# Will this change to a Trainium2 kernel pass its check?

The kernel runs 3 model parts in a row (whispe, codegen350, persimmon) on the 8 cores of one Trainium2 chip. It is written with Tile and Bass and kept as a source tree under src/, which a build step joins into one file. The check builds it, runs it in the instruction-level simulator with the race detector on, and compares the outputs with a reference. The source before the change passes.

## The change

~~~diff
--- a/src/codegen350/order.py
+++ b/src/codegen350/order.py
@@ -10,13 +10,10 @@
     quadnorm.turn(K, 4, 1)
     qkv.project(K, 0, range(1, 3))
     qkv.take(K, 0)
-    fuse.chunk(K, 5)
     qkv.rotate(K, 0)
     qkv.turn_values(K, 0)
     ffn.up(K, 0, 0)
     ffn.gelu(K, 0, 0)
-    for c in (6, 7):
-        fuse.chunk(K, c)
     K.pool.wait_ge(*quadnorm.arrived(K, 4))
     before.deal(K, 2)
     K.pe.wait_ge(K.sem.rq, 2)
@@ -59,6 +56,8 @@
     softmax.piece(K, HEADS, 4, 0, 1)
     pieces(K, 1)
     before_out.add(K, 2)
+    for k in (2, 3, 4):
+        fuse.chunk(K, k)
     K.pool.wait_ge(K.sem.r_p[3][1], exchange.HERE)
     before_out.send(K, 2)
     softmax.values(K, HEADS, 4, 0, 0)
@@ -75,6 +74,8 @@
     next_norm.finish(K)
     ffn.down(K, 0, 1, 0)
     quadnorm.turn(K, 5, 2)
+    for k in (5, 6, 7):
+        fuse.chunk(K, k)
     ffn.down(K, 0, 1, 1)
     for n in range(2):
         ffn.deal(K, 0, n)
--- a/src/persimmon/config.py
+++ b/src/persimmon/config.py
@@ -2,9 +2,10 @@
 from src.whispe.config import LOADS as FIRST
 NAME = "persimmon_"
 CHUNKS, TILES, PIECES = 8, 8, 4
+DOWN = (2, 3, 4, 5, 6, 7, 0, 1)
 BLOCK = 5
 TILE0 = 20
-LOADS = [*(f"wu{c + 8 * f}" for c in range(8) for f in range(2)), *(f"wd{k}{n}" for k in range(8) for n in range(2)), "bd"]
+LOADS = [*(f"wu{c + 8 * f}" for c in range(8) for f in range(2)), *(f"wd{k}{n}" for k in DOWN for n in range(2)), "bd"]
 def load(name):
     return len(FIRST) + len(SECOND) + LOADS.index(name)
 
--- a/src/persimmon/ffn.py
+++ b/src/persimmon/ffn.py
@@ -2,7 +2,7 @@
 from src.common.exchange import HERE, deal_rows
 from src.common.kit import ACT, ALU, halves_first
 from src.common.stream import landed
-from src.persimmon.config import BLOCK, CHUNKS, TILE0, load
+from src.persimmon.config import BLOCK, CHUNKS, DOWN, TILE0, load
 def hid(K):
     return K.mem.hid[:].rearrange("p b m t -> p (b m) t")
 SLOTS = 3
@@ -27,18 +27,18 @@
     K.dve.tensor_tensor(out=halves_first(hid(K)[:, m, :]), in0=split, in1=split, op=ALU.mult).then_inc(S.sq, 1)
 def down_first(K, n, T):
     if (n, T) == (0, 0):
-        K.pe.wait_ge(K.sem.sq, 4)
-        for k in range(4):
+        K.pe.wait_ge(K.sem.sq, 6)
+        for k in DOWN[:4]:
             for half in range(2):
                 K.pe.wait_ge(*landed(K, load(f"wd{k}{half}")))
     ffn.down(K, BLOCK, n, T, terms(K)[:4], stop=False)
 def terms(K):
-    return [(hid(K)[:, k, :], K.mem.wd3[:, k, :]) for k in range(8)]
+    return [(hid(K)[:, k, :], K.mem.wd3[:, k, :]) for k in DOWN]
 def down(K, n, T):
     S, mem = K.sem, K.mem
     if (n, T) == (0, 0):
         K.pe.wait_ge(S.sq, 8)
-        for k in range(4, 8):
+        for k in DOWN[4:]:
             for half in range(2):
                 K.pe.wait_ge(*landed(K, load(f"wd{k}{half}")))
     ffn.down(K, BLOCK, n, T, terms(K)[4:], start=False)
--- a/src/persimmon/fuse.py
+++ b/src/persimmon/fuse.py
@@ -29,6 +29,8 @@
         for s in range(4):
             for g in range(4):
                 c = 4 * s + g
+                if n == 0:
+                    K.pe.wait_ge(*landed(K, load(f"wu{c}")))
                 ins = K.pe.matmul(
                     m.bank(n)[32 * g : 32 * g + 32], lhsT=m.bcol[:, c, :], rhs=m.wu3[:, c, 512 * n : 512 * n + 512], start=s == 0, stop=s == 3
                 )
--- a/src/persimmon/loads.py
+++ b/src/persimmon/loads.py
@@ -1,7 +1,8 @@
 from src.common.exchange import HERE
 from src.common.kit import row
+from src.persimmon.config import DOWN
 FREE = 4
-BEHIND = (("r_h1", 4), ("r_p01", 4), ("r_h3", 4), ("r_h4", 16))
+BEHIND = (("r_h4", 20), ("r_h5", 8))
 def loads(K):
     S, m, w = K.sem, K.mem, lambda n: K.ins["persimmon_" + n]
     wu = w("w_up").rearrange("(f j p u) n -> p (f j) u n", f=2, j=4, u=2)
@@ -9,8 +10,8 @@
     out = [
         *[(m.wu3[:, c], wu[:, c // 2, c % 2]) for low in range(8) for c in (low, low + 8)],
         *[
-            (m.wd3[:, k, cols], wd[:, k, cols], (S.fu, 8) if k < 6 else (S.zp, 3))
-            for k in range(8) for cols in (slice(0, 1024), slice(1024, 2048))
+            (m.wd3[:, k, cols], wd[:, k, cols], (S.fu, 8) if k < 2 else (S.q, 9) if k < 6 else (S.zp, 3))
+            for k in DOWN for cols in (slice(0, 1024), slice(1024, 2048))
         ],
         (m.bd3[:], row(w("b_down")), (S.dn, 12)),
     ]
--- a/src/whispe/order.py
+++ b/src/whispe/order.py
@@ -118,15 +118,12 @@
             tables.turn(K)
         if m == 1:
             quadnorm.turn(K, 3, 0)
-        if m % 2:
-            fuse.chunk(K, 2 + m // 2)
     ffn.down_first(K, 2)
     out.add(K, 1)
     next_norm.read(K, 1)
     pieces(K, 2)
     quadnorm.combine(K, 4)
     next_norm.finish(K, 1)
-    fuse.chunk(K, 4)
 def pieces(K, b):
     for n, T in ffn.PIECES:
         ffn.down(K, b, n, T)
~~~

## Review

The diff moves fuse.chunk calls for chunks 2 to 7 in src/codegen350/order.py and src/whispe/order.py and adds a wait in src/persimmon/fuse.py. This look reads that file from its first line: what does chunk wait for, which tiles does it read and write, and which semaphore does it raise?

~~~text
$ cat -n src/persimmon/fuse.py | sed -n '1,60p'
1	from src.common.kit import ACT, ALU
2	from src.common.stream import landed
3	from src.persimmon.config import load
4	GAIN, BIAS, UP = 8, 16, 4
5	def chunk(K, c):
6	    S, m = K.sem, K.mem
7	    j, u = divmod(c, 2)
8	    K.act.wait_ge(*landed(K, load(f"wu{8 + c}")))
9	    if c >= 2:
10	        K.act.wait_ge(S.fu, c - 1)
11	    tmp = m.tmp3[:, c % 2, :]
12	    K.act.activation(out=tmp, in_=m.wu3[:, 8 + c, :], func=ACT.Copy, scale=m.colb[:, u, GAIN + 4 + j : GAIN + 5 + j]).then_inc(S.fa, 1)
13	    K.dve.wait_ge(*landed(K, load(f"wu{c}")))
14	    if c == 0:
15	        K.dve.wait_ge(S.zp, 3)
16	    K.dve.wait_ge(S.fa, c + 1)
17	    g0 = m.colb[:, u, GAIN + j : GAIN + j + 1]
18	    K.dve.scalar_tensor_tensor(out=m.w3[:, c, :], in0=m.wu3[:, c, :], scalar=g0, in1=tmp, op0=ALU.mult, op1=ALU.add).then_inc(S.fu, 1)
19	def columns(K):
20	    m = K.mem
21	    src = m.colb[:, 0:2, BIAS : BIAS + 8].rearrange("p u r -> p r u").unsqueeze(3).broadcast_to([128, 8, 2, 32])
22	    K.dve.tensor_copy(out=m.bcol[:].rearrange("p (r u) x -> p r u x", u=2), in_=src).then_inc(K.sem.bc, 1)
23	def bias_rows(K):
24	    S, m = K.sem, K.mem
25	    K.pe.wait_ge(S.bc, 1)
26	    K.pe.wait_ge(S.mq, 5)
27	    K.pe.wait_ge(S.ge, 20)
28	    for n in range(2):
29	        for s in range(4):
30	            for g in range(4):
31	                c = 4 * s + g
32	                ins = K.pe.matmul(
33	                    m.bank(n)[32 * g : 32 * g + 32], lhsT=m.bcol[:, c, :], rhs=m.wu3[:, c, 512 * n : 512 * n + 512], start=s == 0, stop=s == 3
34	                )
35	        ins.then_inc(S.br, 1)
36	    for n in range(2):
37	        K.act.wait_ge(S.br, n + 1)
38	        K.act.copy(out=m.brow[:, 512 * n : 512 * n + 512], in_=m.bank(n)).then_inc(S.be, 1)
39	def bias_sum(K):
40	    S, m, out = K.sem, K.mem, K.mem.bank(7)[:, 0:8]
41	    K.pe.wait_ge(S.be, 2)
42	    for t in range(8):
43	        ins = K.pe.matmul(out[:, t : t + 1], lhsT=m.brow[:, 128 * t : 128 * t + 128], rhs=m.ones[:, 0:1], start=True, stop=True)
44	    ins.then_inc(S.bs, 1)
45	    K.dve.wait_ge(S.bs, 1)
46	    up = m.colb[:, 2:4, UP : UP + 4].rearrange("p v r -> p r v")
47	    K.dve.scalar_tensor_tensor(
48	        out=m.bup3[:].rearrange("p (r v) -> p r v", v=2), in0=out.rearrange("p (r v) -> p r v", v=2), scalar=1.0 / 32, in1=up, op0=ALU.mult, op1=ALU.add
49	    ).then_inc(S.bu, 1)
~~~

chunk scales wu3[8+c] into tmp3 on act, then the DVE writes w3[c] and raises fu; PE in bias_rows reads wu3 too. The first hunk of the diff is in src/codegen350/order.py. This look asks where the old chunk calls and bias_rows stand there.

~~~text
$ cat -n src/codegen350/order.py | sed -n '1,80p'
1	from src.codegen350 import ffn, out, qkv
2	from src.codegen350.config import HEADS
3	from src.common import consts, exchange, quadnorm, scores, softmax
4	from src.persimmon import fuse
5	from src.persimmon import norm as next_norm
6	from src.whispe import order as before
7	from src.whispe import out as before_out
8	def layer(K):
9	    qkv.project(K, 0, range(1))
10	    quadnorm.turn(K, 4, 1)
11	    qkv.project(K, 0, range(1, 3))
12	    qkv.take(K, 0)
13	    fuse.chunk(K, 5)
14	    qkv.rotate(K, 0)
15	    qkv.turn_values(K, 0)
16	    ffn.up(K, 0, 0)
17	    ffn.gelu(K, 0, 0)
18	    for c in (6, 7):
19	        fuse.chunk(K, c)
20	    K.pool.wait_ge(*quadnorm.arrived(K, 4))
21	    before.deal(K, 2)
22	    K.pe.wait_ge(K.sem.rq, 2)
23	    K.pe.wait_ge(K.sem.ve, 1)
24	    consts.warm(K, 16, 2)
25	    heads(K, 1)
26	    before_out.send(K, 0)
27	    before_out.send(K, 1)
28	    ffn.up(K, 1, 0)
29	    ffn.gelu(K, 1, 0)
30	    K.pe.wait_ge(K.sem.rr, 4)
31	    K.pe.wait_ge(K.sem.ve, 2)
32	    scores.score_half(K, HEADS, 3, 1, 0)
33	    ffn.up(K, 1, 1)
34	    ffn.gelu(K, 1, 1)
35	    K.act.preload_act_table_set("exp_and_others")
36	    scores.score_half(K, HEADS, 3, 1, 1)
37	    ffn.up(K, 0, 1, tiles=(0,))
38	    scores.maxima_row(K, HEADS, 3, 1)
39	    ffn.up(K, 0, 1, tiles=(1,))
40	    qkv.wait_heads(K)
41	    softmax.piece(K, HEADS, 3, 1, 0)
42	    softmax.piece(K, HEADS, 3, 1, 1)
43	    K.pe.wait_ge(K.sem.ge, 18)
44	    K.pe.wait_ge(K.sem.hs, 5)
45	    scores.score_half(K, HEADS, 4, 0, 0, banks=(0, 6))
46	    softmax.piece(K, HEADS, 3, 1, 2)
47	    softmax.values(K, HEADS, 3, 1, 0)
48	    softmax.piece(K, HEADS, 3, 1, 3)
49	    softmax.values(K, HEADS, 3, 1, 1)
50	    scores.score_half(K, HEADS, 4, 0, 1, banks=(0, 6))
51	    softmax.values(K, HEADS, 3, 1, 2)
52	    softmax.values(K, HEADS, 3, 1, 3)
53	    ffn.mixed(K, 1)
54	    scores.maxima_row(K, HEADS, 4, 0, bank=0)
55	    ffn.down_first(K, 1, range(1))
56	    ffn.turn_mix(K, 1)
57	    ffn.down_first(K, 1, range(1, 2))
58	    softmax.piece(K, HEADS, 4, 0, 0)
59	    softmax.piece(K, HEADS, 4, 0, 1)
60	    pieces(K, 1)
61	    before_out.add(K, 2)
62	    K.pool.wait_ge(K.sem.r_p[3][1], exchange.HERE)
63	    before_out.send(K, 2)
64	    softmax.values(K, HEADS, 4, 0, 0)
65	    softmax.values(K, HEADS, 4, 0, 1)
66	    ffn.mixed(K, 0)
67	    ffn.gelu(K, 0, 1)
68	    ffn.down_first(K, 0)
69	    ffn.turn_mix(K, 0)
70	    out.add(K, 1)
71	    next_norm.read(K)
72	    for T in range(2):
73	        ffn.down(K, 0, 0, T)
74	    quadnorm.combine(K, 5)
75	    next_norm.finish(K)
76	    ffn.down(K, 0, 1, 0)
77	    quadnorm.turn(K, 5, 2)
78	    ffn.down(K, 0, 1, 1)
79	    for n in range(2):
80	        ffn.deal(K, 0, n)
~~~

The lines show chunks 5 to 7 at lines 13 and 19 and no bias_rows up to line 80. The diff moves the wd loads between fu 8, q 9 and zp 3; hazards open are: wd3 or w3 or tmp3 on bytes still live, early hid use, and load order. Where are these tiles and semaphores placed, raised and waited?

~~~text
$ grep -rnE '\b(wu3|wd3|w3|tmp3|hid|bd3|fu|fa|zp|sq)\b|S\.q\b|sem\.q\b|bias_rows|fuse\.' src
src/common/arena.py:17:A2, _ = lay(BASE, ("tmp3", [128, 2, 1024], BF), ("wide", [128, 2, 4, 128], BF))
src/common/arena.py:18:A3, END_A3 = lay(BASE, ("wd3", [128, 8, 2048], BF))
src/common/arena.py:22:    ("w3", [128, 8, 1024], BF),
src/common/arena.py:24:    ("relu3", [128, 4, 256], F32), ("bd3", [1, 2048], BF), ("brow", [128, 1024], BF),
src/common/arena.py:31:D, END_D = lay(END_C, ("wu3", [128, 16, 1024], BF))
src/common/arena.py:47:    ("every", [128, 3, 8, 256], BF), ("hid", [128, 2, 4, 256], BF), ("part", [128, 2, 2, 1024], BF), ("pe", [128, 3, 2, 1024], BF),
src/common/arena.py:52:assert A3["wd3"][2] + 6 * 4096 <= A["wq1"][2]
src/common/ffn.py:12:def gelu(K, t, bias, hid):
src/common/ffn.py:14:    K.act.activation(out=halves_first(hid), in_=slot_of(K, t), func=ACT.Gelu_apprx_tanh, bias=bias).then_inc(K.sem.ge, 1)
src/common/sems.py:6:    mt mg zp zc
src/common/sems.py:12:    sq fa fu bc br be bs bu
src/whispe/order.py:105:            fuse.chunk(K, m // 2)
src/whispe/order.py:114:    fuse.columns(K)
src/whispe/order.py:122:            fuse.chunk(K, 2 + m // 2)
src/whispe/order.py:129:    fuse.chunk(K, 4)
src/whispe/ffn.py:17:            ffn.gelu(K, 4 * b + t, K.mem.colb[:, 2 + t % 2, t // 2 : t // 2 + 1], K.mem.hid[:, b % 2, t, :])
src/whispe/ffn.py:19:    return [(K.mem.hid[:, b % 2, k, :], K.mem.wd1[:, k, :]) for k in range(4)]
src/whispe/qkv.py:22:        ins.then_inc(S.q, 1)
src/whispe/qkv.py:33:    ins.then_inc(S.q, 1)
src/whispe/qkv.py:36:    K.act.wait_ge(S.q, 3 * b + max(x + 1, 2))
src/whispe/oproj.py:40:    ins.then_inc(S.zp, 1)
src/whispe/oproj.py:41:    K.dve.wait_ge(S.zp, b + 1)
src/persimmon/fuse.py:10:        K.act.wait_ge(S.fu, c - 1)
src/persimmon/fuse.py:11:    tmp = m.tmp3[:, c % 2, :]
src/persimmon/fuse.py:12:    K.act.activation(out=tmp, in_=m.wu3[:, 8 + c, :], func=ACT.Copy, scale=m.colb[:, u, GAIN + 4 + j : GAIN + 5 + j]).then_inc(S.fa, 1)
src/persimmon/fuse.py:15:        K.dve.wait_ge(S.zp, 3)
src/persimmon/fuse.py:16:    K.dve.wait_ge(S.fa, c + 1)
src/persimmon/fuse.py:18:    K.dve.scalar_tensor_tensor(out=m.w3[:, c, :], in0=m.wu3[:, c, :], scalar=g0, in1=tmp, op0=ALU.mult, op1=ALU.add).then_inc(S.fu, 1)
src/persimmon/fuse.py:23:def bias_rows(K):
src/persimmon/fuse.py:33:                    m.bank(n)[32 * g : 32 * g + 32], lhsT=m.bcol[:, c, :], rhs=m.wu3[:, c, 512 * n : 512 * n + 512], start=s == 0, stop=s == 3
src/persimmon/order.py:6:    fuse.bias_rows(K)
src/persimmon/order.py:7:    fuse.bias_sum(K)
src/persimmon/ffn.py:6:def hid(K):
src/persimmon/ffn.py:7:    return K.mem.hid[:].rearrange("p b m t -> p (b m) t")
src/persimmon/ffn.py:11:        K.pe.wait_ge(K.sem.fu, CHUNKS)
src/persimmon/ffn.py:13:    ffn.up(K, TILE0 + m, m, K.mem.w3, CHUNKS, lambda c: quadnorm.gathered(K, 2, c))
src/persimmon/ffn.py:20:        K.act.wait_ge(S.sq, m - 3)
src/persimmon/ffn.py:27:    K.dve.tensor_tensor(out=halves_first(hid(K)[:, m, :]), in0=split, in1=split, op=ALU.mult).then_inc(S.sq, 1)
src/persimmon/ffn.py:30:        K.pe.wait_ge(K.sem.sq, 4)
src/persimmon/ffn.py:36:    return [(hid(K)[:, k, :], K.mem.wd3[:, k, :]) for k in range(8)]
(54 lines in all)
~~~

src/common/arena.py lines 17 and 18 put tmp3 (4096 bytes a partition) and wd3 both at BASE, so row k=0 of wd3 covers tmp3 and part of k=1 covers wide. Which other tiles lie under wd3 rows 2 to 7 and under w3 and wu3?

~~~text
$ cat -n src/common/arena.py | sed -n '1,75p'
1	from math import prod
2	from concourse import mybir
3	from src.common.kit import BF, F32
4	BASE, TOP = 16512, 229344
5	def lay(at, *rows):
6	    plan = {}
7	    for name, shape, dtype in rows:
8	        plan[name] = (shape, dtype, at)
9	        at += (prod(shape[1:]) * (4 if dtype == F32 else 2) + 31) // 32 * 32
10	    return plan, at
11	A, END_A = lay(
12	    BASE,
13	    ("x", [128, 6, 1024], BF), ("h1", [128, 8, 768], BF),
14	    ("wq1", [128, 8, 128], BF), ("wk1", [128, 8, 128], BF), ("wv1", [128, 8, 128], BF),
15	    ("bv1", [1, 128], BF), ("bo1", [1, 1024], BF),
16	)
17	A2, _ = lay(BASE, ("tmp3", [128, 2, 1024], BF), ("wide", [128, 2, 4, 128], BF))
18	A3, END_A3 = lay(BASE, ("wd3", [128, 8, 2048], BF))
19	B, END_B = lay(END_A, ("wo1", [128, 8, 1024], BF), ("wu1", [128, 8, 512], BF), ("wd1", [128, 4, 1024], BF))
20	B2, END_B2 = lay(
21	    END_A,
22	    ("w3", [128, 8, 1024], BF),
23	    ("turn_q", [128, 2, 256], BF), ("turn_1", [128, 2, 256], F32), ("turn_2", [128, 2, 256], F32), ("turn_v", [128, 256], BF),
24	    ("relu3", [128, 4, 256], F32), ("bd3", [1, 2048], BF), ("brow", [128, 1024], BF),
25	)
26	C, END_C = lay(
27	    END_B,
28	    ("wq2", [128, 8, 128], BF), ("wk2", [128, 8, 128], BF), ("wv2", [128, 8, 128], BF),
29	    ("wo2", [128, 1024], BF), ("wu2", [128, 8, 512], BF), ("wd2", [128, 4, 1024], BF),
30	)
31	D, END_D = lay(END_C, ("wu3", [128, 16, 1024], BF))
32	E, END_E = lay(
33	    END_D,
34	    ("ident", [128, 128], BF), ("ones", [128, 128], BF), ("sel", [128, 2, 32], BF),
35	    ("quad", [128, 4, 32], F32), ("mask_qk", [128, 128], BF), ("mask_kq", [128, 128], BF),
36	    ("swap", [128, 128], BF), ("s16", [128, 16], F32), ("s32", [128, 32], F32), ("half", [128, 1], F32),
37	    ("veca", [9, 256], BF), ("vecb", [24, 256], BF), ("cola", [128, 4, 9], F32), ("colb", [128, 4, 24], F32),
38	    ("bd12", [33, 1024], BF),
39	    ("vecq", [128, 256], BF), ("spread", [128, 128], BF), ("tableq", [128, 4, 256], BF),
40	    ("cos", [128, 512], BF), ("sin", [128, 512], BF), ("rcos", [128, 4, 16], BF), ("rsin", [128, 4, 16], BF),
41	    ("stat1", [128, 6, 2, 6], F32), ("mv1", [128, 6, 2], F32), ("rstd1", [128, 6], F32),
42	    ("qn", [128, 768], BF), ("kn", [128, 768], BF), ("qa", [128, 2, 768], BF), ("ka", [128, 2, 768], BF), ("v", [128, 6, 2, 65], BF),
43	    ("mcol", [128, 2, 4], BF), ("mpart", [128, 2, 2], BF), ("pT", [128, 4, 2, 256], BF), ("rsum", [128, 4], F32),
44	    ("mix", [128, 5, 2, 128], BF), ("mixT", [128, 2, 256], BF), ("mixg", [32, 3, 8, 128], BF), ("mixgT", [128, 2, 8, 32], BF), ("xq", [128, 3, 256], BF), ("z", [128, 3, 256], F32),
45	    ("stat", [128, 6, 6], F32), ("mv", [128, 6, 2], F32), ("var", [128, 6], F32), ("rstd", [128, 6], F32),
46	    ("cent", [128, 2, 256], F32), ("hq", [128, 2, 256], BF), ("hT", [128, 6, 256], BF),
47	    ("every", [128, 3, 8, 256], BF), ("hid", [128, 2, 4, 256], BF), ("part", [128, 2, 2, 1024], BF), ("pe", [128, 3, 2, 1024], BF),
48	    ("y", [128, 5, 256], BF), ("y3", [128, 4, 128], BF),
49	)
50	E1, _ = lay(E["mixg"][2], ("bcol", [128, 16, 32], BF), ("bup3", [128, 8], F32))
51	PRELUDE = ("s16", "s32")
52	assert A3["wd3"][2] + 6 * 4096 <= A["wq1"][2]
53	assert END_A3 <= END_A and END_B2 <= END_B and END_E <= TOP, (END_A3 - END_A, END_B2 - END_B, END_E - TOP)
54	class Arena:
55	    def __init__(self, nc, stack):
56	        stack.enter_context(nc.sbuf_tensor("arena", [128, TOP - BASE], mybir.dt.uint8))
57	        self.psum = stack.enter_context(nc.psum_tensor("banks", [128, 8 * 512], F32))
58	        self.placed = []
59	        for plan in (A, A2, A3, B, B2, C, D, E, E1):
60	            for name, (shape, dtype, at) in plan.items():
61	                t = nc.alloc_sbuf_tensor_at(name, shape, dtype, offset=at)
62	                setattr(self, name, t)
63	                if name not in PRELUDE:
64	                    self.placed.append(t)
65	    def bank(self, i, n=1):
66	        return self.psum[:, 512 * i : 512 * (i + n)]
~~~

From BASE: x 0-12288, h1 12288-24576, wq1 24576-26624, wk1 to 28672, wv1 to 30720, so wd3 rows 0-2 cover x, rows 3-5 h1, rows 6-7 wq1, wk1, wv1 and biases. Rows 2-5 now go after q 9. Which lines use the load list, BEHIND and FREE, and who issues loads?

~~~text
$ grep -rnE 'BEHIND|FREE|def landed|def loads|r_h[0-9]?\b|\br_h|\.loads\(|import loads|mem\.x\b|m\.x\[|\bh1\b' src
src/schedule.py:2:from src.codegen350 import loads as second_loads
src/schedule.py:8:from src.persimmon import loads as third_loads
src/schedule.py:12:from src.whispe import loads as first_loads
src/schedule.py:20:    whispe_weights = first_loads.loads(K)
src/schedule.py:25:    stream.stream(K, second.load("wq"), second_loads.loads(K))
src/schedule.py:26:    stream.stream(K, third.load("wu0"), third_loads.loads(K))
src/common/outputs.py:2:def landed_rows(K, eng, folds, got):
src/common/arena.py:13:    ("x", [128, 6, 1024], BF), ("h1", [128, 8, 768], BF),
src/common/stream.py:12:def landed(K, k):
src/common/quadnorm.py:49:    gather(K, m.every[:, slot], m.hT[:, q, :], S.r_h[q])
src/common/quadnorm.py:55:    return K.sem.r_h[q], HERE
src/common/sems.py:19:    r_h0 r_h1 r_h2 r_h3 r_h4 r_h5
src/common/sems.py:35:        self.r_h = [getattr(self, f"r_h{q}") for q in range(6)]
src/whispe/norm_in.py:9:        ins = K.dve.bn_stats(out=st[:, g, :], in_=m.x[:, i, 512 * g : 512 * g + 512])
src/whispe/norm_in.py:20:    x = m.x[:, i, :]
src/whispe/norm_in.py:32:        ins = K.pe.transpose(turned(K, b)[:, c, at : at + 128], m.x[:, i, 256 * j + u : 256 * (j + 1) : 2], m.ident[:])
src/whispe/norm_in.py:43:        out, src = m.h1[:, c, block(b)], turned(K, b)[:, c, :]
src/whispe/loads.py:6:    x = lambda i: (m.x[:, i, :], w("x")[128 * i : 128 * i + 128, :])
src/whispe/loads.py:9:def loads(K):
src/whispe/qkv.py:21:            ins = K.pe.matmul(o[:, 256 * x : 256 * x + 256], lhsT=w[:, c, :], rhs=m.h1[:, c, block(b)], start=c == 0, stop=c == 7)
src/whispe/qkv.py:32:            ins = K.pe.matmul(out, lhsT=m.h1[:, c, at : at + 128], rhs=m.wv1[:, c, :], start=False, stop=c == 7)
src/persimmon/loads.py:3:FREE = 4
src/persimmon/loads.py:4:BEHIND = (("r_h1", 4), ("r_p01", 4), ("r_h3", 4), ("r_h4", 16))
src/persimmon/loads.py:5:def loads(K):
src/persimmon/loads.py:17:    at = FREE
src/persimmon/loads.py:18:    for name, count in BEHIND:
src/persimmon/out.py:33:def landed_on(K, eng, n):
src/codegen350/loads.py:2:def loads(K):
~~~

The h1 readers are whispe/qkv.py lines 21 and 32, the x readers whispe/norm_in.py lines 9, 20 and 32; FREE and BEHIND are used only in src/persimmon/loads.py lines 17 and 18. How does that code turn BEHIND counts into waits, and on which positions of the list?

~~~text
$ cat -n src/persimmon/loads.py | sed -n '1,40p'
1	from src.common.exchange import HERE
2	from src.common.kit import row
3	FREE = 4
4	BEHIND = (("r_h1", 4), ("r_p01", 4), ("r_h3", 4), ("r_h4", 16))
5	def loads(K):
6	    S, m, w = K.sem, K.mem, lambda n: K.ins["persimmon_" + n]
7	    wu = w("w_up").rearrange("(f j p u) n -> p (f j) u n", f=2, j=4, u=2)
8	    wd = w("w_down").rearrange("(k p) n -> p k n", p=128)
9	    out = [
10	        *[(m.wu3[:, c], wu[:, c // 2, c % 2]) for low in range(8) for c in (low, low + 8)],
11	        *[
12	            (m.wd3[:, k, cols], wd[:, k, cols], (S.fu, 8) if k < 6 else (S.zp, 3))
13	            for k in range(8) for cols in (slice(0, 1024), slice(1024, 2048))
14	        ],
15	        (m.bd3[:], row(w("b_down")), (S.dn, 12)),
16	    ]
17	    at = FREE
18	    for name, count in BEHIND:
19	        out[at] = (*out[at], (getattr(S, name), HERE))
20	        at += count
21	    return out
~~~

The same grep pointed to landed at src/common/stream.py line 12 and to stream calls in src/schedule.py lines 25 and 26. How are the loads spread over queues, and what does landed(K, k) count for one index of LOADS?

~~~text
$ cat -n src/common/stream.py | sed -n '1,50p'
1	from src.common.sems import RING
2	def stream(K, first, loads, depth=RING):
3	    ring = K.sem.ring
4	    for k, (dst, src, *gates) in enumerate(loads, first):
5	        for gate in gates:
6	            K.sp.wait_ge(*gate)
7	        if k >= RING:
8	            K.sp.wait_ge(ring[k % RING], 16 * (k // RING))
9	        if k >= depth and depth < RING:
10	            K.sp.wait_ge(ring[(k - depth) % RING], 16 * ((k - depth) // RING + 1))
11	        K.sp.dma_start(out=dst, in_=src).then_inc(ring[k % RING], 16)
12	def landed(K, k):
13	    return K.sem.ring[k % RING], 16 * (k // RING + 1)
14	def by_chunk(ap):
15	    return ap.rearrange("(j p u) n -> p j u n", j=4, u=2)
16	def chunked(t):
17	    return t.rearrange("p (j u) n -> p j u n", u=2)
~~~

The new BEHIND adds the r_h4 gate to list position 4 and the r_h5 gate to position 24, and later positions follow in queue order: the new list has wu2 at 4, wd row 2 at 16 and wd row 6 at 24. stream waits on SP in list order. What else runs on SP, who raises r_h by gather, and who waits on q?

~~~text
$ grep -rnE '\bsp\b|SyncE|\bwide\b|def (gather|deal|send|turn|combine|arrived|gathered)\b|HERE =|RING =|gather\(|wu3|S\.q,|sem\.q,|\.fu,|\.fa,' src
src/schedule.py:27:    K.sp.wait_ge(*quadnorm.arrived(K, 5))
src/schedule.py:28:    landed_rows(K, K.sp, (0, 1), K.sem.got0)
src/common/kit.py:10:        self.pe, self.act, self.dve, self.pool, self.sp = nc.tensor, nc.scalar, nc.vector, nc.gpsimd, nc.sync
src/common/outputs.py:12:            K.sp.dma_start(out=out, in_=src[:, :])
src/common/arena.py:17:A2, _ = lay(BASE, ("tmp3", [128, 2, 1024], BF), ("wide", [128, 2, 4, 128], BF))
src/common/arena.py:31:D, END_D = lay(END_C, ("wu3", [128, 16, 1024], BF))
src/common/stream.py:6:            K.sp.wait_ge(*gate)
src/common/stream.py:8:            K.sp.wait_ge(ring[k % RING], 16 * (k // RING))
src/common/stream.py:10:            K.sp.wait_ge(ring[(k - depth) % RING], 16 * ((k - depth) // RING + 1))
src/common/stream.py:11:        K.sp.dma_start(out=dst, in_=src).then_inc(ring[k % RING], 16)
src/common/vectors.py:15:        K.sp.dma_start(out=dst, in_=src).then_inc(K.sem.small, 16)
src/common/quadnorm.py:13:def combine(K, q):
src/common/quadnorm.py:39:def turn(K, q, slot):
src/common/quadnorm.py:49:    gather(K, m.every[:, slot], m.hT[:, q, :], S.r_h[q])
src/common/quadnorm.py:50:def gathered(K, slot, c):
src/common/quadnorm.py:54:def arrived(K, q):
src/common/ffn.py:34:def deal(K, i, n, dst, src, arrival, sent):
src/common/exchange.py:11:def gather(K, dst, src, arrival):
src/common/sems.py:1:RING = 8
src/whispe/norm_in.py:24:def turn(K, i):
src/whispe/order.py:133:def deal(K, b):
src/whispe/ffn.py:36:def deal(K, b, n):
src/whispe/loads.py:18:    pid = K.sp.partition_id()
src/whispe/qkv.py:22:        ins.then_inc(S.q, 1)
src/whispe/qkv.py:33:    ins.then_inc(S.q, 1)
src/whispe/qkv.py:36:    K.act.wait_ge(S.q, 3 * b + max(x + 1, 2))
src/whispe/out.py:7:def send(K, b):
src/whispe/oproj.py:12:def turn(K, b):
src/persimmon/fuse.py:10:        K.act.wait_ge(S.fu, c - 1)
src/persimmon/fuse.py:12:    K.act.activation(out=tmp, in_=m.wu3[:, 8 + c, :], func=ACT.Copy, scale=m.colb[:, u, GAIN + 4 + j : GAIN + 5 + j]).then_inc(S.fa, 1)
src/persimmon/fuse.py:16:    K.dve.wait_ge(S.fa, c + 1)
src/persimmon/fuse.py:18:    K.dve.scalar_tensor_tensor(out=m.w3[:, c, :], in0=m.wu3[:, c, :], scalar=g0, in1=tmp, op0=ALU.mult, op1=ALU.add).then_inc(S.fu, 1)
src/persimmon/fuse.py:33:                    m.bank(n)[32 * g : 32 * g + 32], lhsT=m.bcol[:, c, :], rhs=m.wu3[:, c, 512 * n : 512 * n + 512], start=s == 0, stop=s == 3
src/persimmon/ffn.py:11:        K.pe.wait_ge(K.sem.fu, CHUNKS)
src/persimmon/loads.py:10:        *[(m.wu3[:, c], wu[:, c // 2, c % 2]) for low in range(8) for c in (low, low + 8)],
src/persimmon/loads.py:12:            (m.wd3[:, k, cols], wd[:, k, cols], (S.fu, 8) if k < 6 else (S.zp, 3))
src/persimmon/out.py:27:def send(K, n):
src/codegen350/config.py:7:LOADS = "wq wk wv wo wu0 wu1 wu2 wu3 wd0 wd1 wd2 wd3".split()
src/codegen350/tables.py:9:        K.pool.memset(m.wide[:, x], 1.0 - x).then_inc(S.t2, 1)
src/codegen350/tables.py:13:                ins = K.pool.tensor_copy(out=m.wide[:, x, :, 64 * h + e : 64 * h + 32 : 2], in_=raw[:])
(47 lines in all)
~~~

Open is where chunks 0 and 1 stand, and what chunks 2 to 4 stood between. The diff edits src/whispe/order.py near line 118: what runs on either side of the removed chunks?

~~~text
$ cat -n src/whispe/order.py | sed -n '70,140p'
70	                oproj.project(K, 0)
71	        softmax.values(K, HEADS, b, b, 4)
72	        if b == 2:
73	            quadnorm.combine(K, 0)
74	            oproj.finish(K, 0)
75	        softmax.values(K, HEADS, b, b, 5)
76	        if b == 0:
77	            exchange.wait_hello(K)
78	        oproj.deal_mix(K, b)
79	def blocks(K):
80	    quadnorm.turn(K, 0, 0)
81	    oproj.turn(K, 1)
82	    oproj.project(K, 1)
83	    K.pe.wait_ge(K.sem.tq4, 2)
84	    consts.warm(K, 14, 0)
85	    quadnorm.combine(K, 1)
86	    oproj.finish(K, 1)
87	    consts.warm(K, 36, 0)
88	    for m in range(4):
89	        ffn.up(K, 0, m)
90	        if m == 1:
91	            quadnorm.turn(K, 1, 1)
92	            oproj.turn(K, 2)
93	        if m == 2:
94	            oproj.project(K, 2)
95	    ffn.down_first(K, 0)
96	    quadnorm.combine(K, 2)
97	    oproj.finish(K, 2)
98	    pieces(K, 0)
99	    deal(K, 0)
100	    for m in range(4):
101	        ffn.up(K, 1, m)
102	        if m == 0:
103	            quadnorm.turn(K, 2, 2)
104	        if m % 2:
105	            fuse.chunk(K, m // 2)
106	    tables.widen(K)
107	    ffn.down_first(K, 1)
108	    out.add(K, 0)
109	    next_norm.read(K, 0)
110	    pieces(K, 1)
111	    deal(K, 1)
112	    quadnorm.combine(K, 3)
113	    next_norm.finish(K, 0)
114	    fuse.columns(K)
115	    for m in range(4):
116	        ffn.up(K, 2, m)
117	        if m == 0:
118	            tables.turn(K)
119	        if m == 1:
120	            quadnorm.turn(K, 3, 0)
121	        if m % 2:
122	            fuse.chunk(K, 2 + m // 2)
123	    ffn.down_first(K, 2)
124	    out.add(K, 1)
125	    next_norm.read(K, 1)
126	    pieces(K, 2)
127	    quadnorm.combine(K, 4)
128	    next_norm.finish(K, 1)
129	    fuse.chunk(K, 4)
130	def pieces(K, b):
131	    for n, T in ffn.PIECES:
132	        ffn.down(K, b, n, T)
133	def deal(K, b):
134	    for n in range(2):
135	        ffn.deal(K, b, n)
~~~

SP sends vectors, loads and outputs; chunks 0 and 1 stay (order.py line 105), needing positions 0 to 3, and src/schedule.py line 27 waits for r_h5 only after the loads. The new sq 6 wait in down_first can block PE. After which up tiles does src/persimmon/order.py call down_first, and where do bias_rows and up stand?

~~~text
$ cat -n src/persimmon/order.py | sed -n '1,50p'
1	from src.codegen350 import out as before_out
2	from src.common import consts
3	from src.common.outputs import landed_rows
4	from src.persimmon import ffn, fuse, out
5	def layer(K):
6	    fuse.bias_rows(K)
7	    fuse.bias_sum(K)
8	    consts.warm(K, 44, 0)
9	    for m in range(8):
10	        ffn.up(K, m)
11	        if m % 2:
12	            ffn.relu(K, m - 1)
13	            ffn.relu(K, m)
14	        if m == 2:
15	            before_out.add(K, 0)
16	            before_out.send(K, 0)
17	    landed_rows(K, K.pool, (2,), K.sem.got0b)
18	    landed_rows(K, K.pool, (3, 4), K.sem.got1)
19	    for n in range(4):
20	        for T in range(2):
21	            ffn.down_first(K, n, T)
22	            if n >= 2 and T:
23	                out.add(K, n - 2)
24	                out.send(K, n - 2)
25	            if n == 3 and T:
26	                out.landed_on(K, K.dve, 0)
27	            ffn.down(K, n, T)
28	    for n in (2, 3):
29	        out.add(K, n)
30	        out.send(K, n)
~~~

The grep for hid and sq pointed to src/persimmon/ffn.py lines 6 to 36. Which hid tile does each sq increment cover, what does PE wait for before up and before both down halves, and does any wait still need fu 8 from PE or sq from a later up?

~~~text
$ cat -n src/persimmon/ffn.py | sed -n '1,55p'
1	from src.common import ffn, quadnorm
2	from src.common.exchange import HERE, deal_rows
3	from src.common.kit import ACT, ALU, halves_first
4	from src.common.stream import landed
5	from src.persimmon.config import BLOCK, CHUNKS, TILE0, load
6	def hid(K):
7	    return K.mem.hid[:].rearrange("p b m t -> p (b m) t")
8	SLOTS = 3
9	def up(K, m):
10	    if m == 0:
11	        K.pe.wait_ge(K.sem.fu, CHUNKS)
12	        K.pe.wait_ge(*quadnorm.arrived(K, 5))
13	    ffn.up(K, TILE0 + m, m, K.mem.w3, CHUNKS, lambda c: quadnorm.gathered(K, 2, c))
14	def relu(K, m):
15	    S, mem, t = K.sem, K.mem, TILE0 + m
16	    K.act.wait_ge(S.up, t + 2 - t % 2)
17	    if m == 0:
18	        K.act.wait_ge(S.bu, 1)
19	    if m >= 4:
20	        K.act.wait_ge(S.sq, m - 3)
21	    r = mem.relu3[:, m % 4, :]
22	    K.act.activation(out=r, in_=ffn.slot_of(K, t), func=ACT.Relu, bias=mem.bup3[:, m : m + 1]).then_inc(S.ge, 1)
23	    K.dve.wait_ge(S.ge, t + 1)
24	    if m == 0:
25	        K.dve.wait_ge(S.dn, 20)
26	    split = r.rearrange("q (s T p) -> q s T p", T=2, s=8)
27	    K.dve.tensor_tensor(out=halves_first(hid(K)[:, m, :]), in0=split, in1=split, op=ALU.mult).then_inc(S.sq, 1)
28	def down_first(K, n, T):
29	    if (n, T) == (0, 0):
30	        K.pe.wait_ge(K.sem.sq, 4)
31	        for k in range(4):
32	            for half in range(2):
33	                K.pe.wait_ge(*landed(K, load(f"wd{k}{half}")))
34	    ffn.down(K, BLOCK, n, T, terms(K)[:4], stop=False)
35	def terms(K):
36	    return [(hid(K)[:, k, :], K.mem.wd3[:, k, :]) for k in range(8)]
37	def down(K, n, T):
38	    S, mem = K.sem, K.mem
39	    if (n, T) == (0, 0):
40	        K.pe.wait_ge(S.sq, 8)
41	        for k in range(4, 8):
42	            for half in range(2):
43	                K.pe.wait_ge(*landed(K, load(f"wd{k}{half}")))
44	    ffn.down(K, BLOCK, n, T, terms(K)[4:], start=False)
45	    part = mem.part[:].rearrange("p T a c -> p T (a c)")
46	    sent = [(S.sent_p0, 96), (S.sent_p1, 64)] if n == 0 else []
47	    cols = slice(512 * n, 512 * n + 512)
48	    ffn.keep(K, BLOCK, n, T, part[:, T, cols], sent)
49	    if T == 1:
50	        if n >= SLOTS:
51	            K.pool.wait_ge(S.r_c[n - SLOTS], HERE)
52	        K.pool.wait_ge(S.ea, 2 * BLOCK + n + 1)
53	        K.pool.wait_ge(S.ev, 2 * BLOCK + n + 1)
54	        deal_rows(K, landing(K, n), part[:, :, cols], S.r_l[n], S.sent)
55	def landing(K, n):
~~~

down_first stands at order.py line 21, after the up and relu loop, so sq 6 needs no later PE instruction; the new first half uses tiles 2 to 5. On PE, up waits for fu 8; the SP queue waits for it too, before wd loads. Open is the count q 9, from the earlier grep of src/whispe/qkv.py: is its ninth increment behind the last read of h1?

~~~text
$ cat -n src/whispe/qkv.py | sed -n '1,50p'
1	from src.common.kit import ACT, block, halves_first, heads
2	from src.common.stream import landed
3	from src.whispe.config import load
4	from src.whispe.norm_in import wait_chunk
5	def bank_qk(K, b):
6	    return K.mem.bank(4 + b % 2)
7	def bank_v(K, b):
8	    return K.mem.bank(6 + b % 2)[:, 0:256]
9	def project(K, b):
10	    project_qk(K, b)
11	    project_v(K, b)
12	def project_qk(K, b):
13	    S, m, o = K.sem, K.mem, bank_qk(K, b)
14	    if b == 2:
15	        K.pe.wait_ge(S.qe, 3)
16	    for x, (w, name) in enumerate(((m.wq1, "wq"), (m.wk1, "wk"))):
17	        K.pe.wait_ge(*landed(K, load(name)))
18	        for c in range(8):
19	            if x == 0:
20	                wait_chunk(K, b, c)
21	            ins = K.pe.matmul(o[:, 256 * x : 256 * x + 256], lhsT=w[:, c, :], rhs=m.h1[:, c, block(b)], start=c == 0, stop=c == 7)
22	        ins.then_inc(S.q, 1)
23	def project_v(K, b):
24	    S, m = K.sem, K.mem
25	    K.pe.wait_ge(*landed(K, load("wv")))
26	    if b == 1:
27	        K.pe.wait_ge(S.colv, 1)
28	    for T in range(2):
29	        out, at = bank_v(K, b)[:, 128 * T : 128 * T + 128], 256 * b + 128 * T
30	        K.pe.matmul(out, lhsT=m.ones[0:1, 0:128], rhs=m.bv1[:], start=True, stop=False)
31	        for c in range(8):
32	            ins = K.pe.matmul(out, lhsT=m.h1[:, c, at : at + 128], rhs=m.wv1[:, c, :], start=False, stop=c == 7)
33	    ins.then_inc(S.q, 1)
34	def keep(K, b, x):
35	    S, m = K.sem, K.mem
36	    K.act.wait_ge(S.q, 3 * b + max(x + 1, 2))
37	    if x == 2:
38	        K.act.copy(out=m.v[:, 2 * b : 2 * b + 2, :, 0:64], in_=bank_v(K, b).rearrange("p (T h c) -> p T h c", T=2, h=2)).then_inc(S.qe, 1)
39	        return
40	    dst, apart = ((m.qn, m.qa), (m.kn, m.ka))[x]
41	    bias = m.cola[:, 2 + x, 8:9]
42	    out = dst[:, block(b)]
43	    src = bank_qk(K, b)[:, 256 * x : 256 * x + 256]
44	    if x == 0:
45	        out, src = halves_first(out), src.rearrange("q (s T p) -> q s T p", s=8, T=2)
46	    K.act.activation(out=out, in_=src, func=ACT.Identity, bias=bias).then_inc(S.qe, 1)
47	    if b == 0:
48	        K.pool.wait_ge(S.pw1, 6)
49	    K.pool.wait_ge(S.qe, 3 * b + x + 1)
50	    for h in range(2):
~~~

The lines show three q increments per block, the third after the last h1 read in project_v, so q 9 follows the h1 reads of three blocks. Chunks 2 to 7 no longer order ACT and DVE at their old places, and the last readers of wide were not read. Does the changed kernel build, run free of races and match the reference?

## Verdict

1. The change moves fuse chunks 2-7 later, delays wu2 onward behind r_h4, and loads wd rows as 2-7, 0, 1.
2. Memory: arena.py puts x under wd3 rows 0-2, h1 under 3-5, tmp3 under 0 and wide under 1. Rows 0 and 1 keep fu 8, which chunk 7 still raises. Rows 2-5 wait q 9: whispe/qkv.py lines 22 and 33 give three increments per block, the last after the h1 reads; x is read before h1 is made. Rows 6-7 keep zp 3.
3. bias_rows reads wu3 on PE. Its ge 20 wait formerly followed the ACT chunks; gelu(K, 0, 1) at line 67 now precedes chunks 5-7, but the new landed wait covers all 16 tiles.
4. Queue: chunks 0 and 1 need positions 0-3, before the r_h4 gate. Position 24 is row 6, so r_h5 does not gate wu. Chunks 2-7 stand after turn 4, and 5-7 after turn 5. Of the loads, the fu 8 gate holds back rows 0, 1 and bd3, read after up; the SP steps at src/schedule.py lines 27 and 28 stand behind it too.
5. PE: down_first follows the up loop, so sq 6 cannot block; six squares cover tiles 2-5, and terms pairs hid and wd3 by the same k.
6. Still open: orders between ACT and DVE that the old chunks gave, and the readers of wide. The weightiest risk, the early wd overwrite, is closed; a failure from the open ones is less likely.

Forecast: passes.

## The check

~~~text
tile_stack_whispe_codegen350_persimmon.py: 40 modules, 1457 lines
Relative error of output 0 in the simulator: 3.332e-03
Relative error of output 1 in the simulator: 4.742e-03
Relative error of output 2 in the simulator: 5.692e-03
1 passed
~~~

## What the pass rests on

The check passed, so the answer held; why it passed is not shown. The fu 8 gate of wd rows 0 and 1 stands out, as row 0 lies on tmp3 and chunks 5 to 7 now use tmp3 late. Which exact lines of the changed load list hold that gate?

~~~text
$ cat -n src/persimmon/loads.py | sed -n '1,24p'
1	from src.common.exchange import HERE
2	from src.common.kit import row
3	from src.persimmon.config import DOWN
4	FREE = 4
5	BEHIND = (("r_h4", 20), ("r_h5", 8))
6	def loads(K):
7	    S, m, w = K.sem, K.mem, lambda n: K.ins["persimmon_" + n]
8	    wu = w("w_up").rearrange("(f j p u) n -> p (f j) u n", f=2, j=4, u=2)
9	    wd = w("w_down").rearrange("(k p) n -> p k n", p=128)
10	    out = [
11	        *[(m.wu3[:, c], wu[:, c // 2, c % 2]) for low in range(8) for c in (low, low + 8)],
12	        *[
13	            (m.wd3[:, k, cols], wd[:, k, cols], (S.fu, 8) if k < 2 else (S.q, 9) if k < 6 else (S.zp, 3))
14	            for k in DOWN for cols in (slice(0, 1024), slice(1024, 2048))
15	        ],
16	        (m.bd3[:], row(w("b_down")), (S.dn, 12)),
17	    ]
18	    at = FREE
19	    for name, count in BEHIND:
20	        out[at] = (*out[at], (getattr(S, name), HERE))
21	        at += count
22	    return out
~~~

Line 13 of src/persimmon/loads.py holds the fu 8 gate of rows 0 and 1. With zp 3 in its place the queue still waits for r_h5 at row 6, but no gate of the list counts fu. Does the detector or the read check then report tmp3 against the wd3 loads?

Row 0 of wd3 and tmp3 both start at BASE. The gate fu 8 holds the loads of rows 0 and 1 until the DVE has read tmp3 in chunk 7, and chunks 5 to 7 now stand after quadnorm.turn(K, 5, 2). Without it the SP queue waits at row 6 for r_h5 and then for ring slots, and no lines read make either wait follow those chunks. The load of row 0 should then race with the ACT writes or the DVE reads of tmp3.

~~~diff
--- a/src/persimmon/loads.py
+++ b/src/persimmon/loads.py
@@ -10,7 +10,7 @@
     out = [
         *[(m.wu3[:, c], wu[:, c // 2, c % 2]) for low in range(8) for c in (low, low + 8)],
         *[
-            (m.wd3[:, k, cols], wd[:, k, cols], (S.fu, 8) if k < 2 else (S.q, 9) if k < 6 else (S.zp, 3))
+            (m.wd3[:, k, cols], wd[:, k, cols], (S.zp, 3) if k < 2 else (S.q, 9) if k < 6 else (S.zp, 3))
             for k in DOWN for cols in (slice(0, 1024), slice(1024, 2048))
         ],
         (m.bd3[:], row(w("b_down")), (S.dn, 12)),
~~~

Data race: the race detector likely names a wd3 load of row 0 on SP against an access of tmp3 by ACT or DVE in a late chunk; the build itself should succeed.

~~~text
tile_stack_whispe_codegen350_persimmon.py: 40 modules, 1457 lines
E   concourse.bass_interp.WorkerRaceCondition: Worker process crashed during simulation: 1 (exit code 1), 2 (exit code 1), 3 (exit code 1), 4 (exit code 1), 5 (exit code 1), 6 (exit code 1), 7 (exit code 1), 8 (exit code 1)
E   Worker 1 raised bass_rust.RaceCondition: Single-core race (core 0)
E   WRITE(timed_kernel/wd3_103) without proper synchronization with prior op READ(timed_kernel/tmp3_101) which is DVE instruction #151, but this WRITE is only synchronized with DVE instructions through #149. The current op is SDMA packets on HWDGE queue of SP (qSPDynamicHW) engines 0,1,2,3,4,5,6,7,8,9,10,11,12,13,14,15 (#75 on engine 0).
E   Prior Instruction I-2342 : DVE TensorScalarPtr wait:S[fa]>=7 out=[dt.bfloat16@timed_kernel/w3_107_set+6144:[[8192, 128], [1, 1024]]] in=[dt.bfloat16@timed_kernel/wu3_121_set+6144:[[16384, 128], [1, 1024]], dt.float32@timed_kernel/colb_135_set+11:[[96, 128], [1, 1]], dt.bfloat16@timed_kernel/tmp3_101_set:[[2048, 128], [1, 1024]]] op0=AluOpType.mult reverse0=False op1=AluOpType.add reverse1=False apply_transpose=False is_tensor_scalar_addr=False is_scalar_tensor_tensor=True is_tensor_tensor_scan=False negate_second_output=False  update:S[fu]++1 layer=timed_kernel
E   Current Instruction I-361 :  SP DMACopy wait:S[ring5]>=112 out=[dt.bfloat16@timed_kernel/wd3_103_set:[[16384, 128], [1, 1024]]] in=[dt.bfloat16@persimmon_w_down_set:[[2048, 128], [1, 1024]]] queue=qSPDynamicHW mode=Copy oob_is_err=True cce_op=AluOpType.bypass single_packet=False ant_dge_precooked=True  update:S[ring5]+=16 layer=timed_kernel
E   Prior READ AP: PhysicalAccessPattern(ap=[[2048, 128], [1, 1024]], offset=0, dtype=dt.bfloat16, dynamic_ap_info=None, memref='timed_kernel/tmp3_101', memsetref='timed_kernel/tmp3_101_set', shape_register=None, bass_ap=None)
E   Current WRITE AP: PhysicalAccessPattern(ap=[[16384, 128], [1, 1024]], offset=0, dtype=dt.bfloat16, dynamic_ap_info=None, memref='timed_kernel/wd3_103', memsetref='timed_kernel/wd3_103_set', shape_register=None, bass_ap=None)
E   Shadow view of prior READ:10
E   Shadow view of current WRITE:10
E   Prior Instruction Traceback:
E     File "test_sim_stack_whispe_codegen350_persimmon.py", line 1161, in test_tile_stack_whispe_codegen350_persimmon
E       _rtest()
E     File "test_sim_stack_whispe_codegen350_persimmon.py", line 867, in test_tile_stack_whispe_codegen350_persimmon
E       _ret = tile_stack_whispe_codegen350_persimmon_kernel(tc, ins, outs)
E     File "src/main.py:24, in tile_stack_whispe_codegen350_persimmon_kernel
E       schedule__layers(K)
E     File "src/schedule.py:48, in schedule__layers
E       codegen350_order__layer(K)
E     File "src/codegen350/order.py:78, in codegen350_order__layer
E       persimmon_fuse__chunk(K, k)
E     File "src/persimmon/fuse.py:18, in persimmon_fuse__chunk
E       K.dve.scalar_tensor_tensor(out=m.w3[:, c, :], in0=m.wu3[:, c, :], scalar=g0, in1=tmp, op0=common_kit__ALU.mult, op1=common_kit__ALU.add).then_inc(S.fu, 1)
E   Current Instruction Traceback:
E     File "test_sim_stack_whispe_codegen350_persimmon.py", line 1161, in test_tile_stack_whispe_codegen350_persimmon
E       _rtest()
E     File "test_sim_stack_whispe_codegen350_persimmon.py", line 867, in test_tile_stack_whispe_codegen350_persimmon
E       _ret = tile_stack_whispe_codegen350_persimmon_kernel(tc, ins, outs)
E     File "src/main.py:24, in tile_stack_whispe_codegen350_persimmon_kernel
E       schedule__layers(K)
E     File "src/schedule.py:44, in schedule__layers
E       schedule__weights(K)
E     File "src/schedule.py:26, in schedule__weights
E       common_stream__stream(K, persimmon_config__load("wu0"), persimmon_loads__loads(K))
E     File "src/common/stream.py:11, in common_stream__stream
E       K.sp.dma_start(out=dst, in_=src).then_inc(ring[k % common_sems__RING], 16)
E   caused by RuntimeError: in instruction I-361: OpDebugInfo(OpDebugInfoData { op_name: None, tensorizer_id: None, filename: Some("tile_stack_whispe_codegen350_persimmon.py"), lineno: Some(179), bass_funcname: Some("common_stream__stream"), kernel_name: Some("test_tile_stack_whispe_codegen350_persimmon:timed_kernel"), 
E   (The other workers' errors are in this exception's `raised`, and on stderr.)
1 failed
~~~

## Why

In src/common/arena.py, tmp3 and wd3 both start at BASE, so row 0 of wd3 lies on tmp3. The change moves chunks 5 to 7 after quadnorm.turn(K, 5, 2), and src/persimmon/loads.py keeps rows 0 and 1 behind fu 8, which the DVE raises in chunk 7. With zp 3 as the gate of both rows, a RaceCondition named a wd3 write at row 0 from the SP queue against the DVE read of tmp3 in chunk 6. The runs do not isolate the gate of row 1, q 9, r_h4, r_h5, the landed wait in bias_rows or sq 6. The kernel held while the load of wd3 row 0 waited for the eighth fu increment, and raced when zp 3 replaced that gate.

Read before the verdict: src/persimmon/fuse.py:1-60, src/codegen350/order.py:1-80, src/common/arena.py:1-75, src/persimmon/loads.py:1-40, src/common/stream.py:1-50, src/whispe/order.py:70-140, src/persimmon/order.py:1-50, src/persimmon/ffn.py:1-55, src/whispe/qkv.py:1-50.
